# Will this change to a Trainium2 kernel pass its check?

The kernel runs 4 model parts in a row (aimv2, gmlpb, mamba370, rnnt) on the 8 cores of one Trainium2 chip. It is written with Tile and Bass and kept as a source tree under src/, which a build step joins into one file. The check builds it, runs it in the instruction-level simulator with the race detector on, and compares the outputs with a reference. The source before the change passes.

## The change

~~~diff
--- a/src/aimv2/attend.py
+++ b/src/aimv2/attend.py
@@ -22,7 +22,7 @@
             self.freed[j] = self.exp[b, r0 + j] = k.act(nc.scalar.activation(k[f"pT{s}"][:, 0:n], self.banks[j][:, 0:n], ACT.Exp, scale=SCALE))
             self.slot[b, r0 + j] = s
             self.turn += 1
-    def products(self, b, g):
+    def products(self, b, g, between):
         k, nc, (r0, cnt), nt = self.k, self.k.nc, GROUPS[g], BLOCKS[b][1] // 128
         if g == 0:
             k.dve.hold(nc.tensor, self.acc_free)
@@ -32,11 +32,11 @@
             for t in range(nt):
                 out = self.acc[t // 2][:, 256 * (t % 2):256 * (t % 2) + 129]
                 last = nc.tensor.matmul(out, k[f"pT{s}"][:, 128 * t:128 * t + 128], k["v"][:, r, 0:129], start=r == 0 and t % 2 == 0, stop=r == 9 and t % 2 == 1, skip_group_check=True)
-            self.read[s] = k.pe(last)
-    def finish(self, b):
-        k, nc, (c0, n) = self.k, self.k.nc, BLOCKS[b]
-        nt = n // 128
-        k.pe.hold(nc.vector)
+            self.read[s] = self.last_product = k.pe(last)
+            between(r)
+    def normalize(self, b):
+        k, nc, nt = self.k, self.k.nc, BLOCKS[b][1] // 128
+        k.pe.hold(nc.vector, self.last_product)
         for h in range(nt // 2):
             k.dve(nc.vector.reciprocal(k["rinv"][:, 4 * b + 2 * h:4 * b + 2 * h + 2], self.acc[h][:].rearrange("p (t f) -> p t f", t=2)[:, :, 128]))
         k.dve.hold(nc.vector)
@@ -45,6 +45,8 @@
             out = self.acc[t // 2][:, 256 * (t % 2):256 * (t % 2) + 128]
             last = nc.vector.tensor_scalar(k["mixn"][:, t, :], out, k["rinv"][:, 4 * b + t:4 * b + t + 1], None, ALU.mult)
         self.acc_free = k.dve(last)
+    def place(self, b):
+        k, nc, nt = self.k, self.k.nc, BLOCKS[b][1] // 128
         k.dve.hold(nc.tensor, self.acc_free)
         bank = self.scores.ring.take(nc.tensor)
         ps = bank[:].bitcast(BF16)
--- a/src/aimv2/attention.py
+++ b/src/aimv2/attention.py
@@ -1,72 +1,73 @@
 from src.aimv2.attend import Attend
-from src.aimv2.config import TILES
 from src.aimv2.loads import own_rows, qkv_weight
 from src.aimv2.norm import Norm
 from src.aimv2.plan import XT
 from src.aimv2.qkv import gains, project, scale_weight, values
 from src.aimv2.scores import Scores
 from src.common.dims import LN_EXP
+from src.common.feed import Feed, warm
 from src.common.section import finished, section
 from src.gmlpb.position import permute
+PIECES = (0, 0, 0, 3, 3, 3, 3, 3, 4, 4)
 def attention(k):
     nc = k.nc
     with section(k, "aimv2_attention"):
-        norm = Norm(k, [k.bank[0], k.bank[1]])
-        norm.copied = {}
+        norm = Norm(k, k.bank[0:2])
         nc.scalar.preload_act_table_set(LN_EXP)
         norm.load(0)
         ga, w = k.io[XT], k.io[XT + 1:]
         ga.dma(nc.sync.dma_start(out=k["garows"][:], in_=k.ins["aimv2_g_a"].rearrange("(k p) -> k p", p=128)))
         norm.load(1)
         norm.load(2)
+        norm.load(3)
         qkv_weight(k, 0, w[0])
-        norm.load(3)
+        norm.load(4)
         qkv_weight(k, 1, w[1])
-        norm.load(4)
+        warm(k, k.bank[7], 12)
         gains(k, ga, k.bank[2])
-        for i in range(3):
-            norm.front(i)
-        for i in range(TILES):
-            norm.back(i)
-            if i + 3 < TILES:
-                norm.front(i + 3)
-            if i + XT < TILES:
-                norm.load(i + XT)
+        feed, scaled = Feed(), {}
+        def between(i):
             if i == 1:
+                scaled[0] = (k.dve, scale_weight(k, 0, w[0], nc.vector, k.dve))
+            if i == 3:
+                scaled[1] = (k.dve, scale_weight(k, 1, w[1], nc.vector, k.dve))
                 qkv_weight(k, 2, w[2])
-            if i in (2, 3, 4):
-                c = scale_weight(k, i - 2, w[i - 2])
-                k.dve.hold(nc.tensor, c)
-            if i in (3, 4, 7, 8):
-                project(k, (i + 1) % 2 if i > 4 else i - 3, i // 7, norm, k.bank[2 + ((i + 1) % 2 if i > 4 else i - 3)])
-            if i == 5:
-                values(k, 0, norm, k.bank[4], nc.scalar, k.act)
+                scaled[2] = (k.pool, scale_weight(k, 2, w[2], nc.gpsimd, k.pool))
+                feed.add(project(k, 0, 0, norm, k.bank[2], scaled[0]), project(k, 1, 0, norm, k.bank[3], scaled[1]))
+            if i == 6:
+                feed.add(values(k, 0, norm, k.bank[4], scaled[2]))
+            if i == 7:
+                feed.add(project(k, 0, 1, norm, k.bank[2], scaled[0]), project(k, 1, 1, norm, k.bank[3], scaled[1]))
+            feed.take(PIECES[i])
+        norm.run(between)
         own = own_rows(k, k.io[XT + 4])
         k.stream.issue("gu5")
-        project(k, 0, 2, norm, k.bank[2])
-        project(k, 1, 2, norm, k.bank[3])
-        k.pool.hold(nc.tensor)
+        feed.add(project(k, 0, 2, norm, k.bank[2], scaled[0]), project(k, 1, 2, norm, k.bank[3], scaled[1]))
+        feed.drain()
         k.act.hold(nc.tensor)
         k.dve.hold(nc.tensor)
-        scores = Scores(k, [k.bank[0], k.bank[1]])
-        attend = Attend(k, scores, [k.bank[b] for b in (2, 3, 6, 7)], [k.bank[4], k.bank[5]])
-        values(k, 1, norm, k.bank[5], nc.scalar, k.act, lambda: scores.step(1, 0))
-        values(k, 2, norm, k.bank[4], nc.scalar, k.act, lambda: scores.step(1, 0))
+        scores = Scores(k, k.bank[0:2])
+        attend = Attend(k, scores, [k.bank[b] for b in (2, 3, 6, 7)], k.bank[4:6])
+        feed.add(values(k, 1, norm, k.bank[5], scaled[2]), values(k, 2, norm, k.bank[4], scaled[2]))
+        while feed.take():
+            scores.step(2, 0)
         scores.step(12, 0)
         k.act.hold(nc.tensor)
         k.pe.hold(nc.gpsimd)
         permute(k)
         k.stream.issue("down01")
+        attend.weights(0, 0)
         for b in range(3):
-            attend.weights(b, 0)
             for g in range(3):
-                scores.step(2, b + 1)
                 if g < 2:
                     attend.weights(b, g + 1)
-                scores.step(3, b + 1)
-                attend.products(b, g)
-            scores.step(12, b + 1)
-            end = attend.finish(b)
+                elif b < 2:
+                    attend.weights(b + 1, 0)
+                if g == 0 and b:
+                    attend.place(b - 1)
+                attend.products(b, g, lambda r: scores.step(1 + r % 2, b + 1))
+            attend.normalize(b)
+        end = attend.place(2)
         finished(k, "send1", (k.dve, end))
         finished(k, ["xo_0", "xo_1", "gm_0", "gm_1"], (k.io[XT + 4], own))
 
--- a/src/aimv2/dense.py
+++ b/src/aimv2/dense.py
@@ -38,6 +38,5 @@
         rows = mamba_constants(k, k.io[1])
         weights.columns(k, k.bank[0], k.io[1], rows)
         weights.fold(k)
-        weights.tap_diagonals(k)
         down_first(k, 1, k.bank[4])
 
--- a/src/aimv2/norm.py
+++ b/src/aimv2/norm.py
@@ -1,40 +1,61 @@
-from src.aimv2.config import DIM
+from src.aimv2.config import DIM, TILES
 from src.aimv2.loads import x_tile
 from src.aimv2.plan import XN, XT
 from src.common.dims import ACT, ALU
 from src.common.flips import flip, flip_out
 from src.common.norms import rstd
+ON_DVE = (1, 3, 6, 9)
+ROOTS = ((0, 1), (1, 3), (3, 5), (5, 7), (7, 9), (9, 10))
 class Norm:
     def __init__(self, k, banks):
-        self.k, self.ready, self.freed, self.evac, self.banks, self.drained = k, {}, {}, {}, banks, {}
+        self.k, self.ready, self.freed, self.turned, self.banks = k, {}, {}, {}, banks
+        self.drained, self.square_count, self.root, self.copied = {}, {}, {}, {}
     def load(self, i):
         if i >= XT:
             self.k.dve.hold(self.k.nc.sync, self.freed[i - XT])
         x_tile(self.k, i)
         self.ready[i] = self.k.io[i % XT].n
-    def front(self, i):
-        k, nc = self.k, self.k.nc
-        xt, xn, st = k[f"xt{i % XT}"], k[f"xn{i % XN}"], k["stats1"]
-        junk = k[f"junk{i % 2}"]
-        mean, r = st[:, 0, i:i + 1], st[:, 1, i:i + 1]
-        if i % 2 == 0:
+    def square(self, i):
+        k, nc, xt = self.k, self.k.nc, self.k[f"xt{i % XT}"]
+        junk, mean = k[f"junk{i % 2}"], k["stats1"][:, 0, i:i + 1]
+        if i in ON_DVE:
+            k.io[i % XT].hold(nc.vector, self.ready[i])
+            c = k.dve(nc.vector.scalar_tensor_tensor(junk[:], xt[:], 1 / DIM, xt[:], ALU.mult, ALU.mult, accum_out=mean))
+            self.square_count[i] = (k.dve, c)
+        else:
             k.io[i % XT].hold(nc.scalar, self.ready[i])
             c = k.act(nc.scalar.activation(junk[:], xt[:], ACT.Square, scale=1 / 32, accum_out=mean))
-            wait = [(k.act, c)]
-        else:
-            k.io[i % XT].hold(nc.vector, self.ready[i])
-            c = k.dve(nc.vector.scalar_tensor_tensor(junk[:], xt[:], 1 / DIM, xt[:], ALU.mult, ALU.mult, accum_out=mean))
-            wait = [(k.dve, c)]
-        k.act.hold(nc.vector, rstd(k, r, mean, wait))
+            self.square_count[i] = (k.act, c)
+        for lo, hi in ROOTS:
+            if i == hi - 1:
+                st, wait = k["stats1"], [self.square_count[t] for t in range(lo, hi)]
+                c = rstd(k, st[:, 1, lo:hi], st[:, 0, lo:hi], wait)
+                self.root.update({t: c for t in range(lo, hi)})
+    def scale(self, i):
+        k, nc = self.k, self.k.nc
+        k.act.hold(nc.vector, self.root[i])
         k.io[i % XT].hold(nc.vector, self.ready[i])
         if i >= XN:
-            k.pe.hold(nc.vector, self.evac[i - XN])
-        self.freed[i] = k.dve(nc.vector.tensor_scalar(xn[:], xt[:], r, None, ALU.mult))
-    def back(self, i):
+            k.pe.hold(nc.vector, self.turned[i - XN])
+        self.freed[i] = k.dve(nc.vector.tensor_scalar(k[f"xn{i % XN}"][:], k[f"xt{i % XT}"][:], k["stats1"][:, 1, i:i + 1], None, ALU.mult))
+    def turn(self, i):
         k = self.k
-        k.dve.hold(k.nc.tensor, self.freed[i])
-        if i >= 2:
-            k.dve.hold(k.nc.tensor, self.drained[i - 2])
-        view, self.evac[i] = flip(k, self.banks[i % 2], k[f"xn{i % XN}"], 128, 8)
-        self.drained[i] = flip_out(k, k["hT"][:, :, 128 * i:128 * i + 128], view, self.evac[i])
+        k.dve.hold(k.nc.tensor, max(self.freed[i], self.drained.get(i - 2, 0)))
+        self.view, self.turned[i] = flip(k, self.banks[i % 2], k[f"xn{i % XN}"], 128, 8)
+    def drain(self, i):
+        self.drained[i] = flip_out(self.k, self.k["hT"][:, :, 128 * i:128 * i + 128], self.view, self.turned[i])
+    def run(self, between):
+        for i in range(3):
+            self.square(i)
+        self.scale(0)
+        for i in range(TILES):
+            if i + 3 < TILES:
+                self.square(i + 3)
+            if i + 1 < TILES:
+                self.scale(i + 1)
+            if i + XT - 1 in range(XT, TILES):
+                self.load(i + XT - 1)
+            self.turn(i)
+            self.drain(i)
+            between(i)
 
--- a/src/aimv2/qkv.py
+++ b/src/aimv2/qkv.py
@@ -2,39 +2,39 @@
 from src.common.dims import ALU
 from src.common.flips import flip, flip_out
 def gains(k, lane, bank):
-    nc = k.nc
-    k.pool(nc.gpsimd.memset(k["v"][:, :, 128:129], 1.0))
-    lane.hold(nc.tensor)
+    k.pool(k.nc.gpsimd.memset(k["v"][:, :, 128:129], 1.0))
+    lane.hold(k.nc.tensor)
     view, c = flip(k, bank, k["garows"], 8, 1)
     return flip_out(k, k["ga"][:].unsqueeze(1), view, c)
-def scale_weight(k, i, lane):
-    nc = k.nc
-    lane.hold(nc.vector)
-    k.dve.hold(nc.vector)
+def scale_weight(k, i, lane, engine, mine):
+    lane.hold(engine)
+    k.dve.hold(engine)
     for kt in range(8):
-        last = nc.vector.tensor_scalar(k["wqkv"][:, kt, i], k["wqkv"][:, kt, i], k["ga"][:, kt:kt + 1], None, ALU.mult)
-    return k.dve(last)
-def project(k, i, chunk, norm, bank):
+        last = engine.tensor_scalar(k["wqkv"][:, kt, i], k["wqkv"][:, kt, i], k["ga"][:, kt:kt + 1], None, ALU.mult)
+    return mine(last)
+def project(k, i, chunk, norm, bank, scaled):
     nc, (c0, n, tile) = k.nc, CHUNKS[chunk]
-    k.dve.hold(nc.tensor, norm.drained[tile])
-    if chunk:
-        k.act.hold(nc.tensor, norm.copied[i])
     for kt in range(8):
+        if kt == 0:
+            scaled[0].hold(nc.tensor, scaled[1])
+            k.dve.hold(nc.tensor, norm.drained[tile])
+            k.act.hold(nc.tensor, norm.copied.get(i, 0))
         last = nc.tensor.matmul(bank[:, 0:n], k["wqkv"][:, kt, i, :], k["hT"][:, kt, c0:c0 + n], start=kt == 0, stop=kt == 7)
-    k.pe.hold(nc.scalar, k.pe(last))
-    norm.copied[i] = k.act(nc.scalar.copy(k["qk"[i] + "T"][:, c0:c0 + n], bank[:, 0:n]))
-def values(k, g, norm, bank, engine, lane, step=None):
+        if kt == 7:
+            k.pe.hold(nc.scalar, k.pe(last))
+            norm.copied[i] = k.act(nc.scalar.copy(k["qk"[i] + "T"][:, c0:c0 + n], bank[:, 0:n]))
+        if kt % 2:
+            yield
+def values(k, g, norm, bank, scaled):
     nc, (r0, cnt) = k.nc, VTILES[g]
+    scaled[0].hold(nc.tensor, scaled[1])
     k.dve.hold(nc.tensor, norm.drained[min(9, r0 + cnt - 1)])
     for r in range(cnt):
         for kt in range(8):
             cols = slice(128 * (r0 + r), 128 * (r0 + r) + 128)
             last = nc.tensor.matmul(bank[:, 128 * r:128 * r + 128], k["hT"][:, kt, cols], k["wqkv"][:, kt, 2, :], start=kt == 0, stop=kt == 7)
         if r == cnt - 1:
-            c = k.pe(last)
-        if step:
-            step()
-    k.pe.hold(engine, c)
-    copy = nc.scalar.copy if engine is nc.scalar else nc.vector.tensor_copy
-    return lane(copy(k["v"][:, r0:r0 + cnt, 0:128], bank[:, 0:128 * cnt].rearrange("p (r e) -> p r e", e=128)))
+            k.pe.hold(nc.scalar, k.pe(last))
+            norm.copied["v"] = k.act(nc.scalar.copy(k["v"][:, r0:r0 + cnt, 0:128], bank[:, 0:128 * cnt].rearrange("p (r e) -> p r e", e=128)))
+        yield
 
--- /dev/null
+++ b/src/common/feed.py
@@ -0,0 +1,24 @@
+class Feed:
+    def __init__(self, *pieces):
+        self.queue = list(pieces)
+    def add(self, *pieces):
+        self.queue += pieces
+    def take(self, n=1):
+        for i in range(n):
+            while self.queue:
+                try:
+                    next(self.queue[0])
+                    break
+                except StopIteration:
+                    self.queue.pop(0)
+            else:
+                return i
+        return n
+    def drain(self):
+        while self.take():
+            pass
+def warm(k, bank, n, columns=512):
+    for _ in range(n):
+        last = k.nc.tensor.matmul(bank[:, 0:columns], k["ones"][:], k["ones"][:, 0:1].to_broadcast([128, columns]), start=True, stop=True)
+    return k.pe(last)
+
--- a/src/gmlpb/dense_out.py
+++ b/src/gmlpb/dense_out.py
@@ -16,6 +16,7 @@
         c = pe(nc.tensor.matmul(k.bank[5][0:ABC, :], k["ones"][row, 0:ABC], k["brow"][row, 0:512], start=False, stop=True))
         for h in range(2):
             k.stream.release(f"wout{h}", pe, c)
+        k.stream.issue("rdn1")
         pe.hold(nc.vector, c)
         c = dve(nc.vector.tensor_tensor(y[:], k.bank[5][0:ABC, :], k["y0_0"][:, 0:512], ALU.add))
         finished(k, "y1", (dve, c))
--- a/src/gmlpb/spatial.py
+++ b/src/gmlpb/spatial.py
@@ -2,6 +2,7 @@
 from src.common.dims import ABC
 from src.common.section import finished, section
 from src.gmlpb.config import TILE
+from src.mamba370.weights import tap_diagonals
 def spatial(k):
     nc, pe = k.nc, k.pe
     with section(k, "gmlpb_spatial"):
@@ -21,5 +22,7 @@
         finished(k, "send3", copied[2], copied[3])
         for b in range(4):
             finished(k, f"bank{b}", (pe, pe.n), copied[b])
+        tap_diagonals(k)
         down_rest(k, k.bank[4])
+        k.stream.issue("rup1")
 
--- a/src/rnnt/last.py
+++ b/src/rnnt/last.py
@@ -9,7 +9,6 @@
     nc = k.nc
     with section(k, "last"):
         rows = constants(k, k.io[2])
-        k.stream.issue("rback1")
         nc.scalar.preload_act_table_set(LN_EXP)
         gained, squared = own.gains_out(k)
         scale = own.sums(k, squared, k.bank[1])
@@ -17,10 +16,8 @@
         ready = own.w_out(k, 0, gained, scale, k.bank[0])
         columns(k, k.bank[6], k.io[2], rows)
         ready = drive(k, ready)
-        k.stream.issue("mwo11")
         y2 = own.w_out(k, 1, gained, scale, k.bank[1])
         finished(k, "y2", (k.dve, y2))
-        k.stream.issue("rdn1")
         end = mlp(k, loop(k, ready))
         finished(k, "y3", (k.dve, end))
 
~~~

## Review

The change rewrites the norm, projection and attention order in src/aimv2, moves tap_diagonals from dense.py to spatial.py, moves the issue call for rdn1, drops those for rback1 and mwo11, and adds one for rup1. Which lines of src/ define or use the stream, the issues and tap_diagonals?

~~~text
$ grep -rnE 'stream\.|tap_diagonals|rback1|mwo11|rdn1|rup1|class Stream' src
src/aimv2/down.py:7:        k.stream.ready(nc.tensor, f"down{n}{f // 8}")
src/aimv2/down.py:11:        k.stream.release(f"down{n}{j}", pe, c, last=last_use)
src/aimv2/down.py:19:            k.stream.ready(nc.tensor, f"down{n}{f // 8}")
src/aimv2/down.py:24:            k.stream.release(f"down{n}{j}", pe, c)
src/aimv2/project.py:10:            k.stream.ready(nc.tensor, f"wo{h // 4}")
src/aimv2/project.py:20:        k.stream.release(f"wo{j}", pe, c)
src/aimv2/dense.py:16:        k.stream.issue("win1")
src/aimv2/dense.py:19:        ready = gate_up(k, ready, lambda g: k.stream.issue(ISSUE[g]) if g in ISSUE else None)
src/aimv2/dense.py:41:        weights.tap_diagonals(k)
src/aimv2/attention.py:45:        k.stream.issue("gu5")
src/aimv2/attention.py:59:        k.stream.issue("down01")
src/aimv2/gate_up.py:20:                k.stream.ready(nc.tensor, name)
src/aimv2/gate_up.py:29:                        k.stream.release(name, pe, c)
src/common/section.py:6:    k.stream.restart()
src/common/stream.py:4:class Stream:
src/gmlpb/dense_in.py:31:        k.stream.ready(nc.tensor, name)
src/gmlpb/dense_in.py:65:                k.stream.ready(nc.tensor, name)
src/gmlpb/dense_in.py:73:        k.stream.release(f"win{j}", pe, pe.n)
src/gmlpb/dense_out.py:12:            k.stream.ready(nc.tensor, f"wout{h}")
src/gmlpb/dense_out.py:18:            k.stream.release(f"wout{h}", pe, c)
src/gmlpb/position.py:7:        k.stream.ready(g, name)
src/gmlpb/position.py:13:            k.stream.release(name, k.pool, c)
src/mamba370/own.py:32:        k.stream.ready(nc.tensor, f"mwo{n}{q // 8}")
src/mamba370/own.py:36:        k.stream.release(f"mwo{n}{h}", pe, c)
src/mamba370/weights.py:15:    k.stream.ready(nc.vector, "wzv", "wpg")
src/mamba370/weights.py:34:        k.stream.release(name, dve, c)
src/mamba370/weights.py:35:def tap_diagonals(k):
src/rnnt/drive.py:11:        k.stream.ready(nc.tensor, "rin0", "rin1")
src/rnnt/drive.py:22:        k.stream.release(f"rin{h}", pe, c)
src/rnnt/last.py:12:        k.stream.issue("rback1")
src/rnnt/last.py:20:        k.stream.issue("mwo11")
src/rnnt/last.py:23:        k.stream.issue("rdn1")
src/rnnt/loop.py:29:    k.stream.ready(nc.tensor, "rback0", "rback1")
src/rnnt/loop.py:60:        k.stream.release(f"rback{h}", pe, pe.n)
src/rnnt/mlp.py:9:    k.stream.ready(nc.tensor, "rwo", "rup0", "rup1", "rdn0", "rdn1")
src/rnnt/mlp.py:32:    for name in ("rwo", "rup0", "rup1", "rdn0", "rdn1"):
src/rnnt/mlp.py:33:        k.stream.release(name, pe, pe.n)
~~~

The grep listed stream uses and puts the class in src/common/stream.py from line 4. How do issue, ready, release and restart order loads, and does issue take everything up to the name?

~~~text
$ cat -n src/common/stream.py | sed -n '1,80p'
1	from src.common.arena import RING, SLOT, SLOTS
2	from src.common.lanes import Lane
3	from src.common.section import finished
4	class Stream:
5	    def __init__(self, k, loads):
6	        self.k, self.loads, self.next = k, loads, 0
7	        self.slot = [Lane(k.tc, f"slot{s}") for s in range(SLOTS)]
8	        self.place = {load[0]: i for i, load in enumerate(loads)}
9	        self.credit, self.arrival, self.freed = [()] * SLOTS, {}, set()
10	        k.lanes += self.slot
11	        k.loose |= set(self.slot)
12	    def restart(self):
13	        self.credit, self.arrival = [()] * SLOTS, {}
14	    def issue(self, upto):
15	        k = self.k
16	        while self.next <= self.place[upto]:
17	            name, shape, parts = self.loads[self.next]
18	            s = self.next % SLOTS
19	            old = self.loads[self.next - SLOTS][0] if self.next >= SLOTS else None
20	            assert old is None or old in self.freed, f"{name} would overwrite {old}, which is still in use"
21	            for lane, count in self.credit[s]:
22	                lane.hold(k.nc.sync, count)
23	            t = k.place(name, RING + SLOT * s, shape)
24	            for where, src in parts(k):
25	                self.slot[s].dma(k.nc.sync.dma_start(out=t[where], in_=src))
26	            self.arrival[name] = self.slot[s].n
27	            self.credit[s] = ()
28	            finished(k, name, (self.slot[s], self.slot[s].n))
29	            self.next += 1
30	    def ready(self, engine, *names):
31	        for name in names:
32	            if name in self.arrival:
33	                self.slot[self.place[name] % SLOTS].hold(engine, self.arrival[name])
34	    def release(self, name, lane, count, last=True):
35	        s = self.place[name] % SLOTS
36	        arrived = [(self.slot[s], self.arrival[name])] if name in self.arrival else []
37	        finished(self.k, name, *arrived, (lane, count))
38	        if last:
39	            self.credit[s] = ((lane, count),)
40	            self.freed.add(name)
~~~

Stream.issue at lines 14 to 29 loads all entries up to the name in slot next % SLOTS, asserts the previous occupant is freed, and holds sync on its credit. Line 2 of stream.py imports src/common/lanes.py. How do a lane call, hold and dma count and wait, and what does hold do without a count?

~~~text
$ cat -n src/common/lanes.py | sed -n '1,31p'
1	class Lane:
2	    def __init__(self, tc, name):
3	        self.sem, self.n, self.seen = tc.alloc_semaphore(name), 0, {}
4	    def restart(self):
5	        self.n, self.seen = 0, {}
6	    def __call__(self, inst, by=1):
7	        inst.then_inc(self.sem, by)
8	        self.n += by
9	        return self.n
10	    def dma(self, inst):
11	        return self(inst, 16)
12	    def hold(self, engine, count=None):
13	        count = self.n if count is None else count
14	        if count > self.seen.get(engine.engine, 0):
15	            engine.wait_ge(self.sem, count)
16	            self.seen[engine.engine] = count
17	class Ring:
18	    def __init__(self, items):
19	        self.items, self.turn = list(items), -1
20	        self.credit = [None] * len(self.items)
21	    def restart(self):
22	        self.credit = [None] * len(self.items)
23	    def take(self, *engines):
24	        self.turn += 1
25	        credit = self.credit[self.turn % len(self.items)]
26	        for lane, count in credit or ():
27	            for engine in engines:
28	                lane.hold(engine, count)
29	        return self.items[self.turn % len(self.items)]
30	    def give(self, *credit, back=0):
31	        self.credit[(self.turn - back) % len(self.items)] = credit
~~~

lane.hold waits for the semaphore to be at or above the count. The new norm.py takes XN and XT from src/aimv2/plan.py. Where are xt, xn, junk, hT, wqkv, v and stats1 placed?

~~~text
$ cat -n src/aimv2/plan.py | sed -n '1,44p'
1	from src.aimv2.config import DIM, T
2	from src.common.arena import RECV
3	from src.common.arena import WORK as W
4	from src.common.dims import ABC, BF16, F32, OWN
5	XT, XN, PT = 5, 4, 8
6	PLAN = {
7	    "hT": (W, [128, 8, T], BF16),
8	    "wqkv": (W + 20480, [128, 8, 3, 128], BF16),
9	    "qT": (W + 26624, [128, T], BF16),
10	    "kT": (W + 29184, [128, T], BF16),
11	    "v": (W + 31744, [128, 10, 132], BF16),
12	    "garows": (W + 34400, [8, 128], BF16),
13	    "ga": (W + 34400 + 256, [128, 8], F32),
14	    "stats1": (W + 34688, [128, 2, 16], F32),
15	    "junk0": (W + 34816, [128, DIM], BF16),
16	    "junk1": (W + 36864, [128, DIM], BF16),
17	    **{f"xn{i}": (W + 38912 + 2048 * i, [128, DIM], BF16) for i in range(XN)},
18	    **{f"xt{i}": (W + 47104 + 2048 * i, [128, DIM], BF16) for i in range(XT)},
19	    **{f"pT{i}": (W + 38912 + 1024 * i, [128, 512], BF16) for i in range(PT)},
20	    "diag": (W + 47104, [128, 4, 128], BF16),
21	    "nmb0": (W + 48128, [128, 512], BF16),
22	    "nmb1": (W + 49152, [128, 512], BF16),
23	    "mixn": (W + 50176, [128, 4, 128], BF16),
24	    "send1": (W + 51200, [128, 8, OWN], BF16),
25	    "mx": (W + 53760, [128, 10, 4], F32),
26	    "nm": (W + 53920, [128, 10], F32),
27	    "rinv": (W + 53984, [128, 12], F32),
28	    "recv1": (RECV, [128, 8, OWN], BF16),
29	    "x1_0": (W, [ABC, DIM], F32),
30	    "x1_1": (W + 4096, [128, 512], F32),
31	    "h2_0": (W + 6144, [ABC, DIM], BF16),
32	    "h2_1": (W + 8192, [128, 512], BF16),
33	    "h2T": (W + 9216, [128, 8, OWN], BF16),
34	    "y0_0": (W + 12352, [ABC, DIM], BF16),
35	    "y0_1": (W + 14400, [128, 512], BF16),
36	    "stats2": (W + 15424, [128, 16], F32),
37	    "hid": (W + 32768, [128, 22, OWN], BF16),
38	    "sg0": (W + 39808, [128, 3, OWN], BF16),
39	    "sg1": (W + 40768, [128, 3, OWN], BF16),
40	    "xo_0": (W + 59136, [ABC, DIM], BF16),
41	    "xo_1": (W + 61184, [128, 512], BF16),
42	    "gm_0": (W + 62208, [ABC, DIM], BF16),
43	    "gm_1": (W + 64256, [128, 512], BF16),
44	}
~~~

plan.py puts pT0 to pT7 on xn0 to xn3. How does src/aimv2/attend.py order acc, mixn, pT and scores banks?

~~~text
$ cat -n src/aimv2/attend.py | sed -n '1,65p'
1	from src.aimv2.config import BLOCKS, CLASSES, GROUPS, SCALE
2	from src.aimv2.plan import PT
3	from src.common.dims import A, ACT, ALU, BF16, CORES, STEPS
4	class Attend:
5	    def __init__(self, k, scores, banks, acc):
6	        self.k, self.scores, self.banks, self.acc = k, scores, banks, acc
7	        self.freed, self.read, self.exp, self.slot, self.turn = {}, {}, {}, {}, 0
8	        self.acc_free = self.mix_free = 0
9	    def weights(self, b, g):
10	        k, nc, (r0, cnt), (c0, n) = self.k, self.k.nc, GROUPS[g], BLOCKS[b]
11	        for j in range(cnt):
12	            k.act.hold(nc.tensor, self.freed.get(j, 0))
13	            nc.tensor.matmul(self.banks[j][:, 0:n], k["kT"][:, 128 * (r0 + j):128 * (r0 + j) + 128], k["qT"][:, c0:c0 + n], start=True, stop=False)
14	        k.act.hold(nc.tensor, self.scores.row_count[b])
15	        for j in range(cnt):
16	            row = slice(32 * j, 32 * j + 1)
17	            last = nc.tensor.matmul(self.banks[j][:, 0:n], k["ones"][row, :], k[f"nmb{b % 2}"][row, 0:n], start=False, stop=True)
18	        self.scores.used[b] = c = k.pe(last)
19	        for j in range(cnt):
20	            s = self.turn % PT
21	            k.pe.hold(nc.scalar, max(c, self.read.get(s, 0)))
22	            self.freed[j] = self.exp[b, r0 + j] = k.act(nc.scalar.activation(k[f"pT{s}"][:, 0:n], self.banks[j][:, 0:n], ACT.Exp, scale=SCALE))
23	            self.slot[b, r0 + j] = s
24	            self.turn += 1
25	    def products(self, b, g):
26	        k, nc, (r0, cnt), nt = self.k, self.k.nc, GROUPS[g], BLOCKS[b][1] // 128
27	        if g == 0:
28	            k.dve.hold(nc.tensor, self.acc_free)
29	        for r in range(r0, r0 + cnt):
30	            k.act.hold(nc.tensor, self.exp[b, r])
31	            s = self.slot[b, r]
32	            for t in range(nt):
33	                out = self.acc[t // 2][:, 256 * (t % 2):256 * (t % 2) + 129]
34	                last = nc.tensor.matmul(out, k[f"pT{s}"][:, 128 * t:128 * t + 128], k["v"][:, r, 0:129], start=r == 0 and t % 2 == 0, stop=r == 9 and t % 2 == 1, skip_group_check=True)
35	            self.read[s] = k.pe(last)
36	    def finish(self, b):
37	        k, nc, (c0, n) = self.k, self.k.nc, BLOCKS[b]
38	        nt = n // 128
39	        k.pe.hold(nc.vector)
40	        for h in range(nt // 2):
41	            k.dve(nc.vector.reciprocal(k["rinv"][:, 4 * b + 2 * h:4 * b + 2 * h + 2], self.acc[h][:].rearrange("p (t f) -> p t f", t=2)[:, :, 128]))
42	        k.dve.hold(nc.vector)
43	        k.pe.hold(nc.vector, self.mix_free)
44	        for t in range(nt):
45	            out = self.acc[t // 2][:, 256 * (t % 2):256 * (t % 2) + 128]
46	            last = nc.vector.tensor_scalar(k["mixn"][:, t, :], out, k["rinv"][:, 4 * b + t:4 * b + t + 1], None, ALU.mult)
47	        self.acc_free = k.dve(last)
48	        k.dve.hold(nc.tensor, self.acc_free)
49	        bank = self.scores.ring.take(nc.tensor)
50	        ps = bank[:].bitcast(BF16)
51	        for t in range(nt):
52	            last = nc.tensor.transpose(ps[:, 128 * t:128 * t + 128], k["mixn"][:, t, :], k["ident"][:])
53	        self.mix_free = k.pe(last)
54	        k.pe.hold(nc.vector, self.mix_free)
55	        for blk, lo, cols, core, cores, off, w in CLASSES:
56	            if blk == b:
57	                out, cells = k["send1"][:, core:core + cores, off:off + w], ps[:, lo:lo + cols]
58	                if w == A:
59	                    out, cells = out.rearrange("p c (i j) -> p c i j", i=STEPS), cells.rearrange("p (i c j) -> p c i j", i=STEPS, c=CORES)
60	                else:
61	                    cells = cells.rearrange("p (c l) -> p c l", l=w)
62	                last = nc.vector.tensor_copy(out, cells)
63	        c = k.dve(last)
64	        self.scores.ring.give((k.dve, c))
65	        return c
~~~

The plan also gives mx, nm, diag and nmb0 and nmb1, likely used by the scores class. How does src/aimv2/scores.py step and take its ring, and in what order?

~~~text
$ cat -n src/aimv2/scores.py | sed -n '1,37p'
1	from src.aimv2.config import BLOCKS
2	from src.common.dims import ALU, AX
3	from src.common.lanes import Ring
4	class Scores:
5	    def __init__(self, k, banks):
6	        self.k, self.ring, self.row_count, self.used = k, Ring(banks), {}, {}
7	        self.todo = [(b, t, j) for b, (c0, n) in enumerate(BLOCKS) for t in range(c0 // 128, (c0 + n) // 128) for j in range(3)]
8	    def step(self, count=1, block=None):
9	        k, nc = self.k, self.k.nc
10	        for _ in range(count):
11	            if not self.todo or block is not None and self.todo[0][0] > block:
12	                return
13	            b, t, j = self.todo.pop(0)
14	            c0, n = BLOCKS[j]
15	            bank = self.ring.take(nc.tensor)
16	            k.pe.hold(nc.vector, k.pe(nc.tensor.matmul(bank[:, 0:n], k["qT"][:, 128 * t:128 * t + 128], k["kT"][:, c0:c0 + n], start=True, stop=True)))
17	            self.ring.give((k.dve, k.dve(nc.vector.tensor_reduce(k["mx"][:, t, j:j + 1], bank[:, 0:n], AX.X, ALU.max))))
18	            if not self.todo or self.todo[0][0] > b:
19	                self.close(b)
20	    def close(self, b):
21	        k, nc, (c0, n) = self.k, self.k.nc, BLOCKS[b]
22	        t0, cnt = c0 // 128, n // 128
23	        k.dve.hold(nc.vector)
24	        k.dve(nc.vector.tensor_reduce(k["nm"][:, t0:t0 + cnt], k["mx"][:, t0:t0 + cnt, 0:3], AX.X, ALU.max, negate=True))
25	        k.dve.hold(nc.vector)
26	        if b:
27	            k.pe.hold(nc.vector, self.used["diag"])
28	        for t in range(cnt):
29	            last = nc.vector.tensor_scalar(k["diag"][:, t, :], k["ident"][:], k["nm"][:, t0 + t:t0 + t + 1], None, ALU.mult)
30	        k.dve.hold(nc.tensor, k.dve(last))
31	        bank = self.ring.take(nc.tensor)
32	        self.used["diag"] = k.pe(nc.tensor.matmul(bank[:, 0:n], k["ones"][:], k["diag"][:, 0:cnt, :], start=True, stop=True))
33	        k.pe.hold(nc.scalar, self.used["diag"])
34	        if b > 1:
35	            k.pe.hold(nc.scalar, self.used[b - 2])
36	        self.row_count[b] = k.act(nc.scalar.copy(k[f"nmb{b % 2}"][:, 0:n], bank[:, 0:n]))
37	        self.ring.give((k.act, self.row_count[b]))
~~~

The plan names DIM, T, ABC and OWN, and attend.py uses GROUPS and BLOCKS. Which values do the constants in config.py, dims.py and other files take, and where are GROUPS, BLOCKS, CHUNKS and TILES defined?

~~~text
$ grep -rnE '^[A-Z_0-9, ]+ = ' src
src/main.py:9:EIGHT = ("core_a", "core_b", "hbm")
src/aimv2/config.py:2:T, DIM, HID, HEADS = 1280, 1024, 2816, 8
src/aimv2/config.py:3:SCALE, EPS = 0.088388348, 1e-5
src/aimv2/config.py:4:TILES = 10
src/aimv2/config.py:5:CHUNKS = [(0, 512, 3), (512, 512, 7), (1024, 256, 9)]
src/aimv2/config.py:6:BLOCKS = [(0, 512), (512, 512), (1024, 256)]
src/aimv2/config.py:7:VTILES = [(0, 4), (4, 4), (8, 2)]
src/aimv2/config.py:8:GROUPS = [(0, 4), (4, 4), (8, 2)]
src/aimv2/config.py:9:CLASSES = [(0, 0, 480, 0, 8, 0, A), (0, 480, 32, 0, 8, A, B), (1, 0, 256, 0, 8, AB, C), (1, 256, 256, 0, 4, ABC, D), (2, 0, 256, 4, 4, ABC, D)]
src/aimv2/config.py:10:GROUP_TOKENS = [(0, ABC), (ABC, D)]
src/aimv2/config.py:11:HID_GROUPS = [(0, 3), (3, 3), (6, 3), (9, 3), (12, 3), (15, 3), (18, 3), (21, 1)]
src/aimv2/plan.py:5:XT, XN, PT = 5, 4, 8
src/aimv2/plan.py:6:PLAN = {
src/aimv2/dense.py:10:ISSUE = {1: "win0", 2: "down11", 3: "wout0", 5: "wzv", 6: "mwo00", 7: "mwo01"}
src/aimv2/loads.py:4:ALL = slice(None)
src/aimv2/loads.py:11:FIRST = [(f"wo{j}", [128, 4, 1024], _cols("aimv2_w_o", 0, 1024, 512 * j, 512 * j + 512)) for j in range(2)]
src/aimv2/loads.py:15:DOWN = [[(f"down{n}{j}", [128, 8, 512], _down(n, j, cnt)) for j, cnt in enumerate((8, 8, 6))] for n in range(2)]
src/schedule.py:15:LOADS = [*gmlpb_loads.POSITION, *aimv2_loads.FIRST, *aimv2_loads.DOWN[0], *gmlpb_loads.W_IN, *aimv2_loads.DOWN[1],
src/common/arena.py:3:KB = 1024
src/common/arena.py:4:TOTAL = 206 * KB
src/common/arena.py:5:CONST = 0
src/common/arena.py:6:RECV = 6 * KB
src/common/arena.py:7:WORK = 22 * KB
src/common/arena.py:8:RING = 86 * KB
src/common/arena.py:9:SLOT = 8 * KB
src/common/arena.py:10:SLOTS = 15
src/common/dims.py:2:BF16, F32 = mybir.dt.bfloat16, mybir.dt.float32
src/common/dims.py:3:ACT, ALU, AX = mybir.ActivationFunctionType, mybir.AluOpType, mybir.AxisListType
src/common/dims.py:4:CORES = 8
src/common/dims.py:5:LN_EXP, SILU, GELU, SIGMOID = "natural_log_exp_and_others", "silu_and_others", "gelu_apprx_tanh_and_others", "sigmoid_and_others"
src/common/dims.py:6:STEPS, SEQ = 10, 6
src/common/dims.py:7:A, B, C, D = 60, 4, 32, 64
src/common/dims.py:8:AB, ABC, OWN = A + B, A + B + C, A + B + C + D
src/common/consts.py:3:PLAN = {
src/gmlpb/config.py:1:T, DIM, HALF, TILE, TILES = 768, 512, 1536, 96, 16
src/gmlpb/config.py:2:U_GROUPS = [(0, 5), (5, 5), (10, 5), (15, 1)]
src/gmlpb/plan.py:5:PLAN = {
src/gmlpb/loads.py:3:ALL = slice(None)
src/gmlpb/loads.py:17:POSITION = [(f"wp{h}", [ABC, 4, T], _w_pos(h)) for h in range(2)]
src/gmlpb/loads.py:18:W_IN = [(f"win{j}", [128, 4, 1024], _w_in(j)) for j in (1, 2, 0)]
(61 lines in all)
~~~

The new norm.py calls flip and flip_out. What does src/common/flips.py hold on and count?

~~~text
$ grep -rnE . src/common/flips.py
1:from src.common.dims import ALU, BF16
2:def flip(k, bank, src, n, tiles, width=128):
3:    step = 1024 // tiles
4:    ps = bank[:].bitcast(BF16).rearrange("p (t n) -> p t n", n=step)
5:    for t in range(tiles):
6:        last = k.nc.tensor.transpose(ps[0:width, t, 0:n], src[:, width * t:width * t + width], k["ident"][0:n, 0:n])
7:    return ps[0:width, :, 0:n], k.pe(last)
8:def flip_out(k, out, view, count, cols=None):
9:    k.pe.hold(k.nc.vector, count)
10:    if cols is None:
11:        return k.dve(k.nc.vector.tensor_copy(out, view))
12:    tiles = view.shape[1]
13:    for t in range(tiles):
14:        last = k.nc.vector.tensor_scalar(out[:, t, :], view[:, t, :], cols[:, t:t + 1], cols[:, tiles + t:tiles + t + 1], ALU.mult, ALU.add)
15:    return k.dve(last)
~~~

The new norm.py calls rstd on several columns at once with a list of waits. How does src/common/norms.py treat that list and the column shape?

~~~text
$ grep -rnE . src/common/norms.py
1:from src.common.dims import ACT, ALU
2:def rstd(k, out, var, ready=()):
3:    nc, act = k.nc, k.act
4:    for lane, count in ready:
5:        lane.hold(nc.scalar, count)
6:    act(nc.scalar.activation(out, var, ACT.Ln, bias=k["eps"][0:out.shape[0], :]))
7:    act.hold(nc.scalar)
8:    return act(nc.scalar.activation(out, out, ACT.Exp, scale=-0.5))
9:def row_stats(k, st, x, n, parts, ready=()):
10:    nc, dve = k.nc, k.dve
11:    for lane, count in ready:
12:        lane.hold(nc.vector, count)
13:    for i in range(parts):
14:        dve(nc.vector.bn_stats(st[0:n, 8 + 6 * i:14 + 6 * i], x[0:n, 512 * i:512 * i + 512]))
15:    dve.hold(nc.vector)
16:    c = dve(nc.vector.bn_aggr(st[0:n, 0:2], st[0:n, 8:8 + 6 * parts]))
17:    return rstd(k, st[0:n, 2:3], st[0:n, 1:2], [(dve, c)])
~~~

The lines show junk1 written by ACT for tiles 5 and 7 and by DVE for tile 9 under the new ON_DVE, while DVE reaches square(9) before scale(7), so its last ACT wait is root (5,7). Other hazards: tap_diagonals moved, earlier stream slots, pT and acc reuse, the dropped pool hold. Which lines of src/ place anything on RING, or name junk0, junk1 and dtap?

~~~text
$ grep -rnE '\bRING\b|junk|"dtap"|to_broadcast|gpsimd\.(tensor_scalar|tensor_copy)|kept' src
src/aimv2/norm.py:18:        junk = k[f"junk{i % 2}"]
src/aimv2/norm.py:22:            c = k.act(nc.scalar.activation(junk[:], xt[:], ACT.Square, scale=1 / 32, accum_out=mean))
src/aimv2/norm.py:26:            c = k.dve(nc.vector.scalar_tensor_tensor(junk[:], xt[:], 1 / DIM, xt[:], ALU.mult, ALU.mult, accum_out=mean))
src/aimv2/plan.py:15:    "junk0": (W + 34816, [128, DIM], BF16),
src/aimv2/plan.py:16:    "junk1": (W + 36864, [128, DIM], BF16),
src/common/kit.py:20:        self.kept, self.used, self.loose = {}, None, set()
src/common/kit.py:25:        t = self.kept[name] = self.arena.place(name, offset, shape, dtype)
src/common/kit.py:30:        if name not in self.kept:
src/common/kit.py:33:            self.used[name] = self.kept[name]
src/common/kit.py:34:        return self.kept[name]
src/common/arena.py:8:RING = 86 * KB
src/common/stream.py:1:from src.common.arena import RING, SLOT, SLOTS
src/common/stream.py:23:            t = k.place(name, RING + SLOT * s, shape)
src/mamba370/mix.py:12:        c = k.pe(nc.tensor.matmul(bank[:], k["identf"][0:4, h:h + 1].to_broadcast([4, 128]), k["run"][:], start=True, stop=True))
src/mamba370/link.py:21:    dt = k["dtc"][:].rearrange("p r h -> p (r h)").unsqueeze(2).to_broadcast([128, 16, 64])
src/mamba370/project.py:35:            last = nc.tensor.matmul(bank[:], k["dtap"][:, 4 * f + j, :], k["pre"][:, f, 1 + j:513 + j], start=j == 0, stop=j == 3)
src/mamba370/project.py:66:    return dve(nc.vector.tensor_tensor_scan(run[:], k["ones"][0:4, 0:1].to_broadcast([4, T]), xb[:], 0.0, ALU.mult, ALU.add))
src/mamba370/plan.py:7:    "dtap": (W + 41728, [128, 16, 128], BF16),
src/mamba370/plan.py:15:    "mjunk": (W + 17920, [AB, 512], BF16),
src/mamba370/own.py:8:    c = dve(nc.vector.scalar_tensor_tensor(k["mjunk"][:], y[0:AB, :], 1 / 512, y[0:AB, :], ALU.mult, ALU.mult, accum_out=st[0:AB, 0:1]))
src/mamba370/own.py:17:    gained = dve(nc.vector.tensor_tensor(k["mg"][:], m, k["mcols"][:, 8:24].unsqueeze(2).to_broadcast([128, 16, AB]), ALU.mult))
src/mamba370/weights.py:39:        last = nc.gpsimd.tensor_scalar(k["dtap"][:, j, :], k["ident"][:], k["mcols"][:, 24 + j:25 + j], None, ALU.mult)
~~~

norm.py uses the junk tiles that plan.py places. Stream.issue asserts the old occupant is in freed, and rup1 is now issued after down_rest in spatial. Which names does src/aimv2/down.py release, and with which last flag?

~~~text
$ cat -n src/aimv2/down.py | sed -n '1,26p'
1	from src.common.dims import ABC, ALU, D
2	def down_first(k, n, bank, ready=None, last_use=False):
3	    nc, pe, dve = k.nc, k.pe, k.dve
4	    if ready:
5	        dve.hold(nc.tensor, ready)
6	    for f in range(22):
7	        k.stream.ready(nc.tensor, f"down{n}{f // 8}")
8	        last = nc.tensor.matmul(bank[0:ABC, :], k["hid"][:, f, 0:ABC], k[f"down{n}{f // 8}"][:, f % 8, :], start=f == 0, stop=f == 21)
9	    c = pe(last)
10	    for j in range(3):
11	        k.stream.release(f"down{n}{j}", pe, c, last=last_use)
12	    pe.hold(nc.vector, c)
13	    cols = slice(512 * n, 512 * n + 512)
14	    return dve(nc.vector.tensor_tensor(k["y0_0"][:, cols], bank[0:ABC, :], k["x1_0"][:, cols], ALU.add))
15	def down_rest(k, bank):
16	    nc, pe, dve = k.nc, k.pe, k.dve
17	    for f in range(22):
18	        for n in range(2):
19	            k.stream.ready(nc.tensor, f"down{n}{f // 8}")
20	            last = nc.tensor.matmul(bank[D * n:D * n + D, :], k["hid"][:, f, ABC:ABC + D], k[f"down{n}{f // 8}"][:, f % 8, :], start=f == 0, stop=f == 21)
21	    c = pe(last)
22	    for n in range(2):
23	        for j in range(3):
24	            k.stream.release(f"down{n}{j}", pe, c)
25	    pe.hold(nc.vector, c)
26	    return dve(nc.vector.tensor_tensor(k["y0_1"][:], bank[:], k["x1_1"][:], ALU.add))
~~~

down_rest frees the down names. Between ACT square(7) and DVE square(9), both writing junk1, the lines read contain no wait that orders the two. Does the check report this pair?

## Verdict

1. The change replaces front and back in norm.py by square, scale, turn and drain, batches rstd by ROOTS, reorders attention, and moves tap_diagonals and the stream issues.
2. junk decides. Before, norm.py lines 18 to 26 gave junk0 to ACT and junk1 to DVE. Now junk{i % 2} meets ON_DVE (1, 3, 6, 9): ACT writes junk1 for tiles 5 and 7, DVE for 1, 3 and 9.
3. Closed pairs: 3 to 5 and 6 to 8 by rstd waits on ACT for groups (3,5) and (5,7); 4 to 6 by scale(3), which waits for root (3,5).
4. Open pair 7 to 9: run issues square(9) at i=6 before scale(7). The last ACT wait on DVE is root (5,7), which ACT issues before square(7). drain waits for PE, whose project starts with copied 0; load(9) waits for DVE freed[4]. Nothing orders the two writes.
5. Attention: 1+2 steps over eight rows give the 12 that row_count[1] needs; pT reuse waits on read, acc on acc_free. The dropped pool hold is covered by scaled[2], a pool count after the memset.
6. Stream: down_rest frees the down slots before rup1, wout is freed before rdn1. dtap ends at W+45824, and hid, up to W+39808, stays clear. Tile's ordering across sections was not read and stays open, weighed as small.
7. How the detector joins waits was not shown; the junk1 pair weighs most: data race.

Forecast: data race.

## The check

~~~text
tile_stack_aimv2_gmlpb_mamba370_rnnt.py: 49 modules, 1678 lines
E   concourse.bass_interp.WorkerRaceCondition: Worker process crashed during simulation: 1 (exit code 1), 2 (exit code 1), 3 (exit code 1), 4 (exit code 1), 5 (exit code 1), 6 (exit code 1), 7 (exit code 1), 8 (exit code 1)
E   Worker 1 raised bass_rust.RaceCondition: Single-core race (core 0)
E   WRITE(timed_kernel/junk1_174) without proper synchronization with prior op WRITE(timed_kernel/junk1_174) which is DVE instruction #2, but this WRITE is only synchronized with DVE instructions through #0.
E   Prior Instruction I-176 : DVE TensorScalarPtr wait:S[io1]>=16 out=[dt.bfloat16@timed_kernel/junk1_174_set:[[1024, 128], [1, 1024]], dt.float32@timed_kernel/stats1_167_set+1:[[32, 128], [1, 1]]] in=[dt.bfloat16@timed_kernel/xt1_136_set:[[1024, 128], [1, 1024]], 0.0009765625, dt.bfloat16@timed_kernel/xt1_136_set:[[1024, 128], [1, 1024]]] op0=AluOpType.mult reverse0=False op1=AluOpType.mult reverse1=False apply_transpose=False is_tensor_scalar_addr=False is_scalar_tensor_tensor=True is_tensor_tensor_scan=False negate_second_output=False  update:S[dve]++1 layer=timed_kernel
E   Current Instruction I-189 : DVE TensorScalarPtr wait:S[io3]>=16 out=[dt.bfloat16@timed_kernel/junk1_174_set:[[1024, 128], [1, 1024]], dt.float32@timed_kernel/stats1_167_set+3:[[32, 128], [1, 1]]] in=[dt.bfloat16@timed_kernel/xt3_140_set:[[1024, 128], [1, 1024]], 0.0009765625, dt.bfloat16@timed_kernel/xt3_140_set:[[1024, 128], [1, 1024]]] op0=AluOpType.mult reverse0=False op1=AluOpType.mult reverse1=False apply_transpose=False is_tensor_scalar_addr=False is_scalar_tensor_tensor=True is_tensor_tensor_scan=False negate_second_output=False  update:S[dve]++1 layer=timed_kernel
E   Prior WRITE AP: PhysicalAccessPattern(ap=[[1024, 128], [1, 1024]], offset=0, dtype=dt.bfloat16, dynamic_ap_info=None, memref='timed_kernel/junk1_174', memsetref='timed_kernel/junk1_174_set', shape_register=None, bass_ap=None)
E   Current WRITE AP: PhysicalAccessPattern(ap=[[1024, 128], [1, 1024]], offset=0, dtype=dt.bfloat16, dynamic_ap_info=None, memref='timed_kernel/junk1_174', memsetref='timed_kernel/junk1_174_set', shape_register=None, bass_ap=None)
E   Shadow view of prior WRITE:28
E   Shadow view of current WRITE:28
E   Prior Instruction Traceback:
E     File "test_sim_stack_aimv2_gmlpb_mamba370_rnnt.py", line 1161, in test_tile_stack_aimv2_gmlpb_mamba370_rnnt
E       _rtest()
E     File "test_sim_stack_aimv2_gmlpb_mamba370_rnnt.py", line 867, in test_tile_stack_aimv2_gmlpb_mamba370_rnnt
E       _ret = tile_stack_aimv2_gmlpb_mamba370_rnnt_kernel(tc, ins, outs)
E     File "src/main.py:25, in tile_stack_aimv2_gmlpb_mamba370_rnnt_kernel
E       schedule__run(k)
E     File "src/schedule.py:20, in schedule__run
E       aimv2_attention__attention(k)
E     File "src/aimv2/attention.py:42, in aimv2_attention__attention
E       norm.run(between)
E     File "src/aimv2/norm.py:49, in run
E       self.square(i)
E     File "src/aimv2/norm.py:23, in square
E       c = k.dve(nc.vector.scalar_tensor_tensor(junk[:], xt[:], 1 / aimv2_config__DIM, xt[:], common_dims__ALU.mult, common_dims__ALU.mult, accum_out=mean))
E   Current Instruction Traceback:
E     File "test_sim_stack_aimv2_gmlpb_mamba370_rnnt.py", line 1161, in test_tile_stack_aimv2_gmlpb_mamba370_rnnt
E       _rtest()
E     File "test_sim_stack_aimv2_gmlpb_mamba370_rnnt.py", line 867, in test_tile_stack_aimv2_gmlpb_mamba370_rnnt
E       _ret = tile_stack_aimv2_gmlpb_mamba370_rnnt_kernel(tc, ins, outs)
E     File "src/main.py:25, in tile_stack_aimv2_gmlpb_mamba370_rnnt_kernel
E       schedule__run(k)
E     File "src/schedule.py:20, in schedule__run
E       aimv2_attention__attention(k)
E     File "src/aimv2/attention.py:42, in aimv2_attention__attention
E       norm.run(between)
E     File "src/aimv2/norm.py:53, in run
E       self.square(i + 3)
E     File "src/aimv2/norm.py:23, in square
E       c = k.dve(nc.vector.scalar_tensor_tensor(junk[:], xt[:], 1 / aimv2_config__DIM, xt[:], common_dims__ALU.mult, common_dims__ALU.mult, accum_out=mean))
E   caused by RuntimeError: in instruction I-189: OpDebugInfo(OpDebugInfoData { op_name: None, tensorizer_id: None, filename: Some("tile_stack_aimv2_gmlpb_mamba370_rnnt.py"), lineno: Some(513), bass_funcname: Some("aimv2_norm__Norm.square"), kernel_name: Some("test_tile_stack_aimv2_gmlpb_mamba370_rnnt:timed_kernel"), 
E   (The other workers' errors are in this exception's `raised`, and on stderr.)
1 failed
~~~

## Finding the cause

The check did not name the 7 and 9 pair; it reports DVE write I-189 of junk1 (tile 3, stats1+3) against DVE write I-176 (tile 1), synchronized only through DVE #0, so program order on DVE did not count for this pair. What do the changed lines of src/aimv2/norm.py hold before each junk write?

~~~text
$ cat -n src/aimv2/norm.py | sed -n '1,61p'
1	from src.aimv2.config import DIM, TILES
2	from src.aimv2.loads import x_tile
3	from src.aimv2.plan import XN, XT
4	from src.common.dims import ACT, ALU
5	from src.common.flips import flip, flip_out
6	from src.common.norms import rstd
7	ON_DVE = (1, 3, 6, 9)
8	ROOTS = ((0, 1), (1, 3), (3, 5), (5, 7), (7, 9), (9, 10))
9	class Norm:
10	    def __init__(self, k, banks):
11	        self.k, self.ready, self.freed, self.turned, self.banks = k, {}, {}, {}, banks
12	        self.drained, self.square_count, self.root, self.copied = {}, {}, {}, {}
13	    def load(self, i):
14	        if i >= XT:
15	            self.k.dve.hold(self.k.nc.sync, self.freed[i - XT])
16	        x_tile(self.k, i)
17	        self.ready[i] = self.k.io[i % XT].n
18	    def square(self, i):
19	        k, nc, xt = self.k, self.k.nc, self.k[f"xt{i % XT}"]
20	        junk, mean = k[f"junk{i % 2}"], k["stats1"][:, 0, i:i + 1]
21	        if i in ON_DVE:
22	            k.io[i % XT].hold(nc.vector, self.ready[i])
23	            c = k.dve(nc.vector.scalar_tensor_tensor(junk[:], xt[:], 1 / DIM, xt[:], ALU.mult, ALU.mult, accum_out=mean))
24	            self.square_count[i] = (k.dve, c)
25	        else:
26	            k.io[i % XT].hold(nc.scalar, self.ready[i])
27	            c = k.act(nc.scalar.activation(junk[:], xt[:], ACT.Square, scale=1 / 32, accum_out=mean))
28	            self.square_count[i] = (k.act, c)
29	        for lo, hi in ROOTS:
30	            if i == hi - 1:
31	                st, wait = k["stats1"], [self.square_count[t] for t in range(lo, hi)]
32	                c = rstd(k, st[:, 1, lo:hi], st[:, 0, lo:hi], wait)
33	                self.root.update({t: c for t in range(lo, hi)})
34	    def scale(self, i):
35	        k, nc = self.k, self.k.nc
36	        k.act.hold(nc.vector, self.root[i])
37	        k.io[i % XT].hold(nc.vector, self.ready[i])
38	        if i >= XN:
39	            k.pe.hold(nc.vector, self.turned[i - XN])
40	        self.freed[i] = k.dve(nc.vector.tensor_scalar(k[f"xn{i % XN}"][:], k[f"xt{i % XT}"][:], k["stats1"][:, 1, i:i + 1], None, ALU.mult))
41	    def turn(self, i):
42	        k = self.k
43	        k.dve.hold(k.nc.tensor, max(self.freed[i], self.drained.get(i - 2, 0)))
44	        self.view, self.turned[i] = flip(k, self.banks[i % 2], k[f"xn{i % XN}"], 128, 8)
45	    def drain(self, i):
46	        self.drained[i] = flip_out(self.k, self.k["hT"][:, :, 128 * i:128 * i + 128], self.view, self.turned[i])
47	    def run(self, between):
48	        for i in range(3):
49	            self.square(i)
50	        self.scale(0)
51	        for i in range(TILES):
52	            if i + 3 < TILES:
53	                self.square(i + 3)
54	            if i + 1 < TILES:
55	                self.scale(i + 1)
56	            if i + XT - 1 in range(XT, TILES):
57	                self.load(i + XT - 1)
58	            self.turn(i)
59	            self.drain(i)
60	            between(i)
~~~

norm.py lines 18 to 28 show that square waits for the tile's io lane and for nothing on the last write of the junk tile, so squares 3 and 9 on DVE have no wait that covers the last write, while square(6) has the one in scale(3). With one wait on the count kept for tile i - 2, which shares junk{i % 2}, does the check pass?

The message names two DVE writes of junk1: I-176, square(1) with stats1+1, from norm.py line 49, and I-189, square(3) with stats1+3, from line 53. Before, in front(1) DVE held the act count of an rstd that had waited for the square, so the square of front(3) came after it. Now root (1,3) is awaited on DVE by scale(1), line 55, which run issues after square(3), line 53. Before square(3), DVE waits for root (0,1) in scale(0), line 50, and that says nothing of square(1). In this report both writes are on one engine: DVE is known through #0 and square(1) is #2. The reorder in run set it off. Square(9) likewise lacks a wait for ACT square(7), the pair weighed in the review.

~~~diff
--- a/src/aimv2/norm.py
+++ b/src/aimv2/norm.py
@@ -20,6 +20,9 @@
         junk, mean = k[f"junk{i % 2}"], k["stats1"][:, 0, i:i + 1]
         if i in ON_DVE:
             k.io[i % XT].hold(nc.vector, self.ready[i])
+            if i > 1:
+                lane, count = self.square_count[i - 2]
+                lane.hold(nc.vector, count)
             c = k.dve(nc.vector.scalar_tensor_tensor(junk[:], xt[:], 1 / DIM, xt[:], ALU.mult, ALU.mult, accum_out=mean))
             self.square_count[i] = (k.dve, c)
         else:
~~~

The check likely passes. DVE squares 3, 6 and 9 now wait for squares 1, 4 and 7, and ACT squares are ordered by the rstd waits of ROOTS. The awaited squares are issued earlier, so the new waits should close no cycle. The rest of the change likely holds, though Tile's order across sections was not read.

~~~text
tile_stack_aimv2_gmlpb_mamba370_rnnt.py: 49 modules, 1681 lines
E   concourse.bass_interp.WorkerRaceCondition: Worker process crashed during simulation: 1 (exit code 1), 3 (exit code 1), 4 (exit code 1), 6 (exit code 1), 7 (exit code 1), 8 (exit code 1)
E   Worker 1 raised bass_rust.PsumBankConflict: PSUM bank conflict (core 0): PE WRITE(bank0) and the earlier DVE READ(bank0) both use PSUM bank 0, partitions 0-31, and nothing orders them: the earlier instruction is DVE instruction #145 and engine PE is only synchronized with DVE instructions through #143. Two engines may not access one 2048-byte PSUM bank within the same 32-partition quadrant at the same time, reads included and whether or not their bytes overlap (here partitions 0-127 on DVE and 0-95 on PE): the bank is one single-ported RAM per partition and the hardware does not arbitrate. On trn2 the NEFF runs to completion and NRT reports TRAINIUM_NC_ERROR_TYPE_PSUM_COLLISION (NRT_EXEC_COMPLETED_WITH_ERR, code 1004), a colliding read can return corrupted data and a colliding Activation or DVE write is mostly dropped; measured for every pairing of a PE write, an Activation read or write and a DVE read or write in one block, clean across quadrants and across banks. Order the two with a semaphore wait, or put them on different banks. (neuron-cc's scheduler fences such pairs, in a 
E   Prior Instruction I-2009 : DVE TensorCopy wait:S[pe]>=138 out=[dt.float32@timed_kernel/mcols_2007_set:[[40, 128], [1, 40]]] in=[dt.bfloat16@bank0_set:[[1024, 128], [1, 40]]]  update:S[dve]++1 layer=timed_kernel
E   Current Instruction I-2113 :  PE Matmult wait:S[DMAHOSTGEN2_88]>=16 out=[dt.float32@bank0_set:[[512, 96], [1, 384]]] in=[dt.bfloat16@timed_kernel/wposT_1133_set:[[6144, 96], [1, 384]], dt.bfloat16@timed_kernel/recv2_2105_set:[[1536, 96], [1, 96]]] start_tensor_calc=True stop_tensor_calc=False tile_size=(128, 128) tile_position=(0, 0)  layer=timed_kernel
E   Prior READ AP: PhysicalAccessPattern(ap=[[1024, 128], [1, 40]], offset=0, dtype=dt.bfloat16, dynamic_ap_info=None, memref='bank0', memsetref='bank0_set', shape_register=None, bass_ap=None)
E   Current WRITE AP: PhysicalAccessPattern(ap=[[512, 96], [1, 384]], offset=0, dtype=dt.float32, dynamic_ap_info=None, memref='bank0', memsetref='bank0_set', shape_register=None, bass_ap=None)
E   Prior Instruction Traceback:
E     File "test_sim_stack_aimv2_gmlpb_mamba370_rnnt.py", line 1161, in test_tile_stack_aimv2_gmlpb_mamba370_rnnt
E       _rtest()
E     File "test_sim_stack_aimv2_gmlpb_mamba370_rnnt.py", line 867, in test_tile_stack_aimv2_gmlpb_mamba370_rnnt
E       _ret = tile_stack_aimv2_gmlpb_mamba370_rnnt_kernel(tc, ins, outs)
E     File "src/main.py:25, in tile_stack_aimv2_gmlpb_mamba370_rnnt_kernel
E       schedule__run(k)
E     File "src/schedule.py:24, in schedule__run
E       aimv2_dense__dense(k)
E     File "src/aimv2/dense.py:39, in aimv2_dense__dense
E       mamba370_weights__columns(k, k.bank[0], k.io[1], rows)
E     File "src/mamba370/weights.py:12, in mamba370_weights__columns
E       return common_flips__flip_out(k, k["mcols"][:].unsqueeze(1), view, c)
E     File "src/common/flips.py:11, in common_flips__flip_out
E       return k.dve(k.nc.vector.tensor_copy(out, view))
E   Current Instruction Traceback:
E     File "test_sim_stack_aimv2_gmlpb_mamba370_rnnt.py", line 1161, in test_tile_stack_aimv2_gmlpb_mamba370_rnnt
E       _rtest()
E     File "test_sim_stack_aimv2_gmlpb_mamba370_rnnt.py", line 867, in test_tile_stack_aimv2_gmlpb_mamba370_rnnt
E       _ret = tile_stack_aimv2_gmlpb_mamba370_rnnt_kernel(tc, ins, outs)
E     File "src/main.py:25, in tile_stack_aimv2_gmlpb_mamba370_rnnt_kernel
E       schedule__run(k)
E     File "src/schedule.py:26, in schedule__run
E       gmlpb_spatial__spatial(k)
E     File "src/gmlpb/spatial.py:16, in gmlpb_spatial__spatial
E       nc.tensor.matmul(ps[0:common_dims__ABC, 0:384], recv[:, c, gmlpb_config__TILE * q:gmlpb_config__TILE * q + gmlpb_config__TILE], wposT[:, c, 384 * th:384 * th + 384], start=c == 0, stop=False)
E   (The other workers' errors are in this exception's `raised`, and on stderr.)
1 failed
~~~

The junk race is gone; the check now reports PE writing bank0 at spatial.py line 16 against the DVE read I-2009 of bank0 from columns, weights.py line 12, called at dense.py line 39, with PE synchronized only through DVE #143. What does src/aimv2/dense.py finish for bank0?

~~~text
$ cat -n src/aimv2/dense.py | sed -n '1,42p'
1	from src.aimv2.down import down_first
2	from src.aimv2.gate_up import gate_up
3	from src.aimv2.project import norm, project
4	from src.common.dims import GELU, LN_EXP, SILU
5	from src.common.section import finished, section
6	from src.gmlpb import dense_in
7	from src.gmlpb.loads import constants
8	from src.mamba370 import weights
9	from src.mamba370.loads import constants as mamba_constants
10	ISSUE = {1: "win0", 2: "down11", 3: "wout0", 5: "wzv", 6: "mwo00", 7: "mwo01"}
11	def dense(k):
12	    nc = k.nc
13	    with section(k, "aimv2_dense"):
14	        rows = constants(k, k.io[0])
15	        added, c = project(k)
16	        k.stream.issue("win1")
17	        ready = norm(k, added, c)
18	        nc.scalar.preload_act_table_set(SILU)
19	        ready = gate_up(k, ready, lambda g: k.stream.issue(ISSUE[g]) if g in ISSUE else None)
20	        nc.scalar.preload_act_table_set(LN_EXP)
21	        ready = down_first(k, 0, k.bank[4], ready)
22	        dense_in.columns(k, k.bank[5], rows)
23	        ready = dense_in.norm_in(k, ready, [k.bank[6]])
24	        nc.scalar.preload_act_table_set(GELU)
25	        done = dense_in.second_half(k, ready, k.bank[0:3])
26	        nc.scalar.preload_act_table_set(LN_EXP)
27	        c = dense_in.norm_second(k, done)
28	        ready = dense_in.rstd_second(k, c)
29	        send = dense_in.scale_second(k, ready)
30	        finished(k, "gvn", (k.dve, send))
31	        finished(k, ["bank0", "bank1", "bank2"], (k.act, done[2]), (k.pe, k.pe.n))
32	        nc.scalar.preload_act_table_set(GELU)
33	        banks = [k.bank[b] for b in (3, 6, 7, 5)]
34	        counts = dense_in.first_half(k, banks)
35	        dense_in.gelu_first(k, counts, banks)
36	        nc.scalar.preload_act_table_set(LN_EXP)
37	        k.dve.hold(nc.sync, send)
38	        rows = mamba_constants(k, k.io[1])
39	        weights.columns(k, k.bank[0], k.io[1], rows)
40	        weights.fold(k)
41	        down_first(k, 1, k.bank[4])
~~~

Whether bank0 carries an early end in the dense section depends on the finished calls in it and its callees. Which lines of src/ call finished, and for which names?

~~~text
$ grep -rnE 'finished\(' src
src/aimv2/dense.py:30:        finished(k, "gvn", (k.dve, send))
src/aimv2/dense.py:31:        finished(k, ["bank0", "bank1", "bank2"], (k.act, done[2]), (k.pe, k.pe.n))
src/aimv2/attention.py:71:        finished(k, "send1", (k.dve, end))
src/aimv2/attention.py:72:        finished(k, ["xo_0", "xo_1", "gm_0", "gm_1"], (k.io[XT + 4], own))
src/common/section.py:18:def finished(k, names, *at):
src/common/stream.py:28:            finished(k, name, (self.slot[s], self.slot[s].n))
src/common/stream.py:37:        finished(self.k, name, *arrived, (lane, count))
src/gmlpb/dense_out.py:22:        finished(k, "y1", (dve, c))
src/gmlpb/dense_out.py:23:        finished(k, "send4", (dve, norm_in(k, c, k.bank[6])))
src/gmlpb/spatial.py:22:        finished(k, "send3", copied[2], copied[3])
src/gmlpb/spatial.py:24:            finished(k, f"bank{b}", (pe, pe.n), copied[b])
src/mamba370/sequence.py:44:        finished(k, "send5", (k.dve, end))
src/rnnt/last.py:20:        finished(k, "y2", (k.dve, y2))
src/rnnt/last.py:22:        finished(k, "y3", (k.dve, end))
~~~

dense.py line 31 ends bank0, bank1 and bank2 at done[2] and the pe count, but line 39 uses bank0 again in columns, and the finished calls in dense hold no later end for it. Which lines of src/ take a bank, so that bank1 and bank2 can be settled too?

~~~text
$ grep -rnE '\.bank\[|bank=|bank\)' src
src/aimv2/down.py:15:def down_rest(k, bank):
src/aimv2/project.py:11:            last = nc.tensor.matmul(k.bank[n][0:ABC, :], recv[:, h, 0:ABC], k[f"wo{h // 4}"][:, h % 4, 512 * n:512 * n + 512], start=h == 0, stop=h == 7)
src/aimv2/project.py:14:        out.append(dve(nc.vector.tensor_tensor(x0[:, cols], k.bank[n][0:ABC, :], k["xo_0"][:, cols], ALU.add)))
src/aimv2/project.py:17:            last = nc.tensor.matmul(k.bank[2][D * n:D * n + D, :], recv[:, h, ABC:ABC + D], k[f"wo{h // 4}"][:, h % 4, 512 * n:512 * n + 512], start=h == 0, stop=h == 7)
src/aimv2/project.py:33:    added1 = dve(nc.vector.tensor_tensor(x1[:], k.bank[2][:], k["xo_1"][:], ALU.add))
src/aimv2/project.py:40:    c = pe(nc.tensor.matmul(k.bank[3][:, 0:1], k["fold"][:], st[:, 4:5], start=True, stop=True))
src/aimv2/project.py:41:    ready = rstd(k, st[:, 5:6], k.bank[3][:, 0:1], [(pe, c)])
src/aimv2/project.py:45:        view, c = flip(k, k.bank[6 + n], h0[:, 512 * n:512 * n + 512], ABC, 4)
src/aimv2/project.py:50:    view, c = flip(k, k.bank[0], h1[:], 128, 4)
src/aimv2/dense.py:21:        ready = down_first(k, 0, k.bank[4], ready)
src/aimv2/dense.py:22:        dense_in.columns(k, k.bank[5], rows)
src/aimv2/dense.py:23:        ready = dense_in.norm_in(k, ready, [k.bank[6]])
src/aimv2/dense.py:25:        done = dense_in.second_half(k, ready, k.bank[0:3])
src/aimv2/dense.py:33:        banks = [k.bank[b] for b in (3, 6, 7, 5)]
src/aimv2/dense.py:39:        weights.columns(k, k.bank[0], k.io[1], rows)
src/aimv2/dense.py:41:        down_first(k, 1, k.bank[4])
src/aimv2/attention.py:15:        norm = Norm(k, k.bank[0:2])
src/aimv2/attention.py:26:        warm(k, k.bank[7], 12)
src/aimv2/attention.py:27:        gains(k, ga, k.bank[2])
src/aimv2/attention.py:36:                feed.add(project(k, 0, 0, norm, k.bank[2], scaled[0]), project(k, 1, 0, norm, k.bank[3], scaled[1]))
src/aimv2/attention.py:38:                feed.add(values(k, 0, norm, k.bank[4], scaled[2]))
src/aimv2/attention.py:40:                feed.add(project(k, 0, 1, norm, k.bank[2], scaled[0]), project(k, 1, 1, norm, k.bank[3], scaled[1]))
src/aimv2/attention.py:45:        feed.add(project(k, 0, 2, norm, k.bank[2], scaled[0]), project(k, 1, 2, norm, k.bank[3], scaled[1]))
src/aimv2/attention.py:49:        scores = Scores(k, k.bank[0:2])
src/aimv2/attention.py:50:        attend = Attend(k, scores, [k.bank[b] for b in (2, 3, 6, 7)], k.bank[4:6])
src/aimv2/attention.py:51:        feed.add(values(k, 1, norm, k.bank[5], scaled[2]), values(k, 2, norm, k.bank[4], scaled[2]))
src/aimv2/qkv.py:4:def gains(k, lane, bank):
src/aimv2/gate_up.py:12:    banks = Ring([(k.bank[2 * i], k.bank[2 * i + 1]) for i in range(2)])
src/common/kit.py:11:            self.k.used[f"bank{b}"] = self.k.arena.bank[b]
src/common/kit.py:12:        return self.k.arena.bank[b]
src/gmlpb/dense_out.py:14:                last = nc.tensor.matmul(k.bank[5][0:ABC, :], prod[:, u, :], k[f"wout{h}"][:, u % 8, :], start=u == 0, stop=False)
src/gmlpb/dense_out.py:16:        c = pe(nc.tensor.matmul(k.bank[5][0:ABC, :], k["ones"][row, 0:ABC], k["brow"][row, 0:512], start=False, stop=True))
src/gmlpb/dense_out.py:21:        c = dve(nc.vector.tensor_tensor(y[:], k.bank[5][0:ABC, :], k["y0_0"][:, 0:512], ALU.add))
src/gmlpb/dense_out.py:23:        finished(k, "send4", (dve, norm_in(k, c, k.bank[6])))
src/gmlpb/position.py:16:    nc, ring = k.nc, Ring([k.bank[6], k.bank[7]])
src/gmlpb/spatial.py:14:                ps = k.bank[2 * q + th]
src/gmlpb/spatial.py:26:        down_rest(k, k.bank[4])
src/mamba370/link.py:3:def columns(k, ready, bank):
src/mamba370/link.py:12:def values(k, ready, bank):
src/mamba370/project.py:38:    def gate(self, f, bank):
(66 lines in all)
~~~

dense.py lines 32 to 35 run first_half and gelu_first after the early end, in src/gmlpb/dense_in.py. Do those functions touch gvn or a bank outside the list passed in, and which stream names do they release?

~~~text
$ cat -n src/gmlpb/dense_in.py | sed -n '20,80p'
20	    c = dve(nc.vector.tensor_scalar(xn[:], x[:, 0:DIM], st[:, 0:1], st[:, 2:3], ALU.subtract, ALU.mult))
21	    dve.hold(nc.tensor, c)
22	    view, c = flip(k, banks[0], xn[:], ABC, 4)
23	    return flip_out(k, k["ghT"][:], view, c, k["gcols"])
24	def second_half(k, ready, banks):
25	    nc, pe, act = k.nc, k.pe, k.act
26	    k.dve.hold(nc.tensor, ready)
27	    done = []
28	    for j in range(3):
29	        ps = banks[j]
30	        (name, c0, n), = _weight(k, HALF + 512 * j, 512)
31	        k.stream.ready(nc.tensor, name)
32	        for kt in range(4):
33	            nc.tensor.matmul(ps[0:ABC, :], k["ghT"][:, kt, :], k[name][:, kt, c0:c0 + n], start=kt == 0, stop=False)
34	        c = pe(nc.tensor.matmul(ps[0:ABC, :], k["ones"][32:33, 0:ABC], k["brow"][32:33, 512 * j:512 * j + 512], start=False, stop=True))
35	        pe.hold(nc.scalar, c)
36	        done.append(act(nc.scalar.activation(k["gv"][:, 512 * j:512 * j + 512], ps[0:ABC, :], ACT.Gelu_apprx_tanh)))
37	    return done
38	def norm_second(k, done):
39	    nc, act, dve = k.nc, k.act, k.dve
40	    v, st = k["gv"], k["gstats"]
41	    for j in range(3):
42	        act.hold(nc.vector, done[j])
43	        dve(nc.vector.bn_stats(st[:, 8 + 6 * j:14 + 6 * j], v[:, 512 * j:512 * j + 512]))
44	    dve.hold(nc.vector)
45	    return dve(nc.vector.bn_aggr(st[:, 0:2], st[:, 8:26]))
46	def rstd_second(k, ready):
47	    st = k["gstats"]
48	    return rstd(k, st[:, 2:3], st[:, 1:2], [(k.dve, ready)])
49	def scale_second(k, ready):
50	    nc, dve = k.nc, k.dve
51	    v, vn, st = k["gv"], k["gvn"], k["gstats"]
52	    k.act.hold(nc.vector, ready)
53	    dve(nc.vector.tensor_scalar(vn[:], v[:], st[:, 0:1], st[:, 2:3], ALU.subtract, ALU.mult))
54	    dve.hold(nc.vector)
55	    dve(nc.vector.tensor_tensor(vn[:], vn[:], k["gs"][:], ALU.mult))
56	    dve.hold(nc.vector)
57	    return dve(nc.vector.tensor_tensor(vn[:], vn[:], k["bs"][:], ALU.add))
58	def first_half(k, banks):
59	    nc, pe, out = k.nc, k.pe, []
60	    for g, (u0, cnt) in enumerate(U_GROUPS):
61	        ps = banks[g]
62	        for i in range(cnt):
63	            f = TILE * (u0 + i)
64	            for name, c0, n in _weight(k, f, TILE):
65	                k.stream.ready(nc.tensor, name)
66	                lo = (1024 * int(name[3]) + c0) - f
67	                o = ps[lo:lo + n, TILE * i:TILE * i + ABC]
68	                for kt in range(4):
69	                    nc.tensor.matmul(o, k[name][:, kt, c0:c0 + n], k["ghT"][:, kt, :], start=kt == 0, stop=False)
70	                last = nc.tensor.matmul(o, k["brow"][0:1, f + lo:f + lo + n], k["ones"][0:1, 0:ABC], start=False, stop=True)
71	        out.append(pe(last))
72	    for j in range(3):
73	        k.stream.release(f"win{j}", pe, pe.n)
74	    return out
75	def gelu_first(k, counts, banks):
76	    for g, (u0, cnt) in enumerate(U_GROUPS):
77	        k.pe.hold(k.nc.scalar, counts[g])
78	        view = banks[g][0:ABC, 0:TILE * cnt].rearrange("p (i t) -> p i t", t=TILE)
79	        c = k.act(k.nc.scalar.activation(k["uT"][:, u0:u0 + cnt, :], view, ACT.Gelu_apprx_tanh))
80	    return c
~~~

The exchange of gvn stands between dense and spatial in schedule.py, and gpsimd work in dense likely delayed it. Does src/common/exchange.py show which engine sends and what it waits for?

~~~text
$ cat -n src/common/exchange.py | sed -n '1,5p'
1	def send(kit, out, src, pattern, rearrange=False):
2	    with kit.tc.collective(replica_groups=[list(range(8))], shared_outs=[out], sems=1) as cc:
3	        how = {"rearrange": pattern} if rearrange else {"repeat": pattern}
4	        inc = cc.remote_dma_broadcast_einops(out, src, remote_sem=cc.sems[0], **how)
5	        cc.wait_inc(cc.sems[0], inc, acquire=[out])
~~~

The banks in first_half and gelu_first are 3, 6, 7 and 5, and no write to gvn follows scale_second; exchange.py names no waiting engine. So bank0 is the early end that columns outlives, and columns returns the count of its DVE copy. With that count as the end of bank0, does the check pass?

The message names DVE copy I-2009 from bank0 to mcols (dense.py line 39, weights.py line 12, flips.py line 11), then spatial's matmul I-2113 into bank0 (spatial.py line 16), where PE knows DVE through #143 and the copy is #145. Line 31 of dense.py ends bank0 at act done[2] and the pe count, and section.py line 12 takes that early end instead of the ends of the section, so spatial's matmul into bank0 gets no wait for the later copy from that end. Before, tap_diagonals, called between fold and the last down_first of dense, held gpsimd for the dve count so far (weights.py line 37); the exchange of gvn, and so recv2, likely came after that. The diff line that removes weights.tap_diagonals from dense.py likely took this cover away.

~~~diff
--- a/src/aimv2/dense.py
+++ b/src/aimv2/dense.py
@@ -36,7 +36,8 @@
         nc.scalar.preload_act_table_set(LN_EXP)
         k.dve.hold(nc.sync, send)
         rows = mamba_constants(k, k.io[1])
-        weights.columns(k, k.bank[0], k.io[1], rows)
+        read = weights.columns(k, k.bank[0], k.io[1], rows)
+        finished(k, "bank0", (k.act, done[2]), (k.dve, read))
         weights.fold(k)
         down_first(k, 1, k.bank[4])
 
~~~

The check likely passes. Spatial's first matmul into bank0 now waits for the DVE copy in columns, which itself waits for the PE transposes, while bank1 and bank2 keep their early end and tap_diagonals stays in spatial. Other work in dense that the old gpsimd wait covered is likely ordered by the section ends.

~~~text
tile_stack_aimv2_gmlpb_mamba370_rnnt.py: 49 modules, 1682 lines
Relative error of output 0 in the simulator: 3.386e-03
Relative error of output 1 in the simulator: 5.303e-03
Relative error of output 2 in the simulator: 7.126e-03
Relative error of output 3 in the simulator: 8.393e-03
1 passed
~~~

The fix was run again with one part left out at a time (lines of the changed kernel):
- src/aimv2/dense.py:39: needed; without it: E   concourse.bass_interp.WorkerRaceCondition: Worker process crashed during simulation: 1 (exit code 1), 4 (exit code 1), 5 (exit code 1), 6 (exit code 1), 7 (exit code 1)
- src/aimv2/norm.py:23: needed; without it: E   concourse.bass_interp.WorkerRaceCondition: Worker process crashed during simulation: 1 (exit code 1), 2 (exit code 1), 3 (exit code 1), 4 (exit code 1), 5 (exit code 1), 6 (exit code 1), 7 (exit c

## Why

In norm.py, run issues square(3) on DVE before scale(1) makes DVE wait for root (1,3). Squares 1 and 3 both write junk1, and the first check raised RaceCondition on that pair. With a wait for square i - 2 that report was gone; the runs do not isolate squares 7 and 9.

The second check raised PsumBankConflict: the end that dense.py gave bank0 left out the later DVE read in columns, and spatial's PE matmul was not ordered after it. With that read in the end the check passed. Why the source before the change held there was not isolated.

The first try slipped in expecting the rest of the change to hold: bank0 still lacked that order.

In these runs, later DVE squares into junk1 held with a wait covering the earlier one, direct or through rstd; square(3) without one failed.

Read before the verdict: src/common/stream.py:1-80, src/common/lanes.py:1-31, src/aimv2/plan.py:1-44, src/aimv2/attend.py:1-65, src/aimv2/scores.py:1-37, src/aimv2/down.py:1-26.
